# Will this change to a Trainium2 kernel pass its check?

The kernel runs 3 model parts in a row (beit, qwen317, starcoder3) on the 8 cores of one Trainium2 chip. It is written with Tile and Bass and kept as a source tree under src/, which a build step joins into one file. The check builds it, runs it in the instruction-level simulator with the race detector on, and compares the outputs with a reference. The source before the change passes.

## The change

~~~diff
--- a/src/beit/mlp.py
+++ b/src/beit/mlp.py
@@ -58,11 +58,12 @@
 def send(k, x, tiles, ends):
     for w in ends:
         k.nc.gpsimd.wait_ge(k.s.fw[w % 2], 2 * (w // 2) + 2)
-    exchange.scatter(k, x, tiles_of(k, "bgot", tiles), tiles_of(k, "bpart", tiles))
+    exchange.scatter(k, x, tiles_of(k, "bgot" if tiles[0] >= 3 else "blate", tiles), tiles_of(k, "bpart", tiles))
 def leave(k, at, x_in, tiles):
     t, n, o = k.t, at.n, own(k, tiles)
     for x in x_in:
         k.nc.tensor.wait_ge(k.s.got[x], 16)
-    sums = fold(k, n, [tiles_of(k, "bgot", (m,))[:, 0, :] for m in tiles], 8)
+    got = tiles_of(k, "bgot" if tiles[0] >= 3 else "blate", tiles)
+    sums = fold(k, n, [got[:, i, :] for i in range(len(tiles))], 8)
     return residual.add(k, at._replace(n=n + 1), n, sums, "ls_m", o.start, o.stop, t.by[:, o, :])
 
--- a/src/beit/plan.py
+++ b/src/beit/plan.py
@@ -11,14 +11,15 @@
     *stack(arena.BEIT_W, 0, 1, ("bqkv_w", [128, 3, 8, 128], BF), ("bo_w", [128, 1024], BF)),
     *stack(arena.BEIT_W + 8_192, 0, 4, ("bup_w", [128, 8, 512], BF), ("bdown_w", [128, 4, 1024], BF)),
     *stack(arena.ACTS, 0, 0, ("bx", [128, 5, 1024], BF), ("bh0", [128, 8, 640], BF), ("bxn", [128, 2, 1024], BF)),
-    *stack(arena.ACTS, 1, 5, ("bgot_r", [128, 3, 1024], BF)),
+    *stack(arena.ACTS, 1, 2, ("bgot_r", [128, 3, 1024], BF)),
+    *stack(6_144, 4, 7, ("blate", [128, 3, 1024], BF)),
     *stack(arena.ACTS + 6_144, 1, 2, ("bgot_l", [128, 2, 1024], BF)),
     *stack(arena.ACTS + 10_240, 1, 4, ("bhall_r", [128, 384, 8], BF)),
     *stack(arena.ACTS + 16_384, 1, 2, ("bhall_l", [128, 256, 8], BF)),
     *stack(arena.ACTS + 20_480, 1, 1, ("bpts", [128, 2, 640], BF), ("bmix", [128, 128], BF)),
     *stack(arena.ACTS + 24_576, 0, 4, ("bpart_r", [128, 3, 1024], BF)),
     *stack(arena.ACTS + 30_720, 0, 2, ("bpart_l", [128, 2, 1024], BF)),
-    *stack(arena.ACTS + 34_816, 0, 5, ("bxt", [128, 80, 8], F32)),
+    *stack(arena.ACTS + 34_816, 0, 7, ("bxt", [128, 80, 8], F32)),
     *stack(arena.ACTS + 37_376, 0, 4, ("bhs", [128, 80, 8], BF)),
     *stack(arena.ACTS + 38_656, 0, 1, ("bqkv", [128, 5, 384], BF), ("bqkt", [128, 3, 640], BF), ("bpos", [128, 2, 1152], BF), ("bp", [128, 2, 2, 640], BF)),
     *stack(arena.ACTS + 38_656, 2, 4, ("bhr", [128, 2, 512], BF), ("bhidt", [128, 2, 512], BF)),
@@ -51,6 +52,8 @@
     i = VECTORS.index(name)
     return (k.t.bvecf if f32 else k.t.bvec)[:, 8 * i:8 * i + 8]
 def tiles_of(k, name, tiles):
+    if name == "blate":
+        return k.t.blate[:]
     last = tiles[0] >= 3
     whole = getattr(k.t, f"{name}_{'l' if last else 'r'}")[:]
     size = whole.shape[1] // (2 if last else 3)
--- a/src/qwen317/plan.py
+++ b/src/qwen317/plan.py
@@ -15,7 +15,7 @@
            ("qp", [128, 4, 256], BF), ("qpts", [128, 2, 512], BF), ("qmix", [128, 2, 256], BF)),
     *stack(A + 62_720, 0, 3, ("qcg", [128, 2, 3, 128], F32), ("qsg", [128, 2, 3, 128], F32), ("qcs", [128, 2, 2, 64], BF), ("qg", [128, 2, 128], BF)),
     *stack(A + 62_720, 5, 9, ("qrows", [33, 3072], BF)),
-    *stack(6_400, 2, 3, ("qz", [128, 256, 8], BF)),
+    *stack(6_144, 2, 3, ("qz", [128, 256, 8], BF)),
     *stack(A + 42_752, 4, 5, ("qhall", [128, 256, 16], BF)),
     *stack(A + 50_944, 2, 5, ("qhs", [128, 32, 16], BF), ("qzs", [128, 32, 8], BF)),
     *stack(A + 52_480, 2, 6, ("qx", [128, 32, 16], F32)),
--- a/src/schedule.py
+++ b/src/schedule.py
@@ -25,8 +25,8 @@
             at = beit_front(k)
             at, turned = beit_handover(k, at)
             at, *before = qwen_attention(k, at, turned)
-            at, y0 = qwen_mlp(k, at, *before)
-            star_mlp(k, at, y0)
+            at = qwen_mlp(k, at, *before)
+            star_mlp(k, at)
             finish(k)
         with tc.If(nc.sync.partition_id() == 0):
             for i in range(2):
@@ -177,16 +177,13 @@
             if i == h == 0:
                 norm.table(k)
                 at = q_tok.enter_finish(k, at, 1, 14)
-                nc.gpsimd.wait_ge(s.got[14], 16)
-                b_mlp.send(k, 12, (0, 1, 2), [beit_down])
     at = q_mlp.down(k, at._replace(w=w + 2), 0, w + 1, 10)
     q_attn.send(k, 15, 0, (at.w - 2, at.w - 1))
-    at = b_mlp.leave(k, at, (12,), (0, 1, 2))
-    by_done, w = (s.nd, at.dve), at.w
+    nc.gpsimd.wait_ge(s.got[15], 16)
+    b_mlp.send(k, 12, (0, 1, 2), [beit_down])
+    w = at.w
     for h in range(2):
         q_mlp.block(k, w, w, 1, 0, h, 14)
-    at = rows(k, at, t.by[:], t.brows[:], by_done, (by_act, by_act))
-    y0 = (at.n - 2, at.n - 1)
     stream.issue(k, star.loads(k, 2, ((s.pw, 2 * w + 2),)))
     q_mlp.block(k, w + 1, w, 1, 1, 0, 14)
     norm.table(k)
@@ -202,12 +199,12 @@
     q_attn.send(k, 16, 1, (at.w - 2, at.w - 1))
     nc.gpsimd.wait_ge(s.pw, 2 * at.w)
     exchange.grant(k, 1)
-    return at, y0
+    return at
 def publish(k, x, y, out, ends):
     for n in ends:
         k.nc.gpsimd.wait_ge(k.s.fn[n % 4], n // 4 + 1)
     exchange.gather_rows(k, x, y[:, :].rearrange("(m r p) f -> m r p f", p=16, r=8), out)
-def star_mlp(k, at, y0):
+def star_mlp(k, at):
     nc, s, t = k.nc, k.s, k.t
     w = at.w
     for h in range(2):
@@ -228,7 +225,9 @@
     at = s_tok.arrive_finish(k, at, 1, 18)
     for i in (1, 2):
         at = s_mlp.down(k, at, 0, i, turned, 21 + i)
-    publish(k, 19, k.y[0], t.brows[:], y0)
+    at = b_mlp.leave(k, at, (12,), (0, 1, 2))
+    at = rows(k, at, t.by[:], t.brows[:], (s.nd, at.dve), (by_act, by_dve))
+    publish(k, 19, k.y[0], t.brows[:], (at.n - 2, at.n - 1))
     at = rows(k, at, t.qy[:], t.qrows[:32, :2048], y1_done, (by_act, by_dve))
     for n in (at.n - 4, at.n - 3):
         nc.scalar.wait_ge(s.fn[n % 4], n // 4 + 1)
--- a/src/starcoder3/plan.py
+++ b/src/starcoder3/plan.py
@@ -5,7 +5,7 @@
 A, Q = arena.ACTS, arena.QWEN_W
 ROWS = [
     *stack(14_848, 0, 9, ("srow", [1, 768], BF)),
-    *stack(6_144, 0, 9, ("pick", [33, 32], BF)),
+    *stack(17_664, 0, 9, ("pick", [33, 32], BF)),
     *stack(Q, 4, 7, ("sup0_w", [128, 16, 768], BF)),
     *stack(arena.BEIT_W + 12_288, 5, 7, ("sup1_w", [128, 8, 768], BF)),
     *stack(Q + 24_576, 6, 7, ("sdown_w", [128, 6, 3072], BF)),
~~~

## Review

The diff moves b_mlp.send and b_mlp.leave in src/schedule.py to later places and gives the received tiles a new home, blate, at offset 6,144 of stages 4 to 7. What stands ahead of and behind the moved calls in the schedule around the hunks?

~~~text
$ cat -n src/schedule.py | sed -n '150,229p'
150	        at = q_attn.mix(k, at, m, u + 2 * m)
151	        warm(k, at.n, 2)
152	        n = at.n - 1
153	        if m == 1:
154	            at = q_tok.enter_sum(k, at, 0, 10)
155	        if m == 0:
156	            for eng in (nc.scalar, nc.vector):
157	                for x in (5, 6):
158	                    eng.wait_ge(s.sent[x], 16)
159	        at = q_attn.project(k, at, m, n, 10 + m)
160	    done = (s.pw, 2 * at.w)
161	    at = q_tok.enter_finish(k, at, 0, 13)
162	    n = at.n
163	    at = b_mlp.up(k, at, 2, 4)
164	    b_mlp.activate(k, 4, n, before)
165	    at = mlp_down(k, at, 2, 4, n, 2)
166	    sent = at.w - 1
167	    return q_tok.enter_sum(k, at, 1, 11), done, sent
168	def qwen_mlp(k, at, attention_done, beit_down):
169	    nc, s, t = k.nc, k.s, k.t
170	    stream.issue(k, qwen.loads(k, 4, (s.got[13], 16)))
171	    stream.issue(k, star.loads(k, 0, (attention_done,)))
172	    stream.issue(k, star.loads(k, 1, ((s.got[15], 16),)))
173	    w = at.w
174	    for i in range(2):
175	        for h in range(2):
176	            q_mlp.block(k, w + i, w, 0, i, h, 13)
177	            if i == h == 0:
178	                norm.table(k)
179	                at = q_tok.enter_finish(k, at, 1, 14)
180	                nc.gpsimd.wait_ge(s.got[14], 16)
181	                b_mlp.send(k, 12, (0, 1, 2), [beit_down])
182	    at = q_mlp.down(k, at._replace(w=w + 2), 0, w + 1, 10)
183	    q_attn.send(k, 15, 0, (at.w - 2, at.w - 1))
184	    at = b_mlp.leave(k, at, (12,), (0, 1, 2))
185	    by_done, w = (s.nd, at.dve), at.w
186	    for h in range(2):
187	        q_mlp.block(k, w, w, 1, 0, h, 14)
188	    at = rows(k, at, t.by[:], t.brows[:], by_done, (by_act, by_act))
189	    y0 = (at.n - 2, at.n - 1)
190	    stream.issue(k, star.loads(k, 2, ((s.pw, 2 * w + 2),)))
191	    q_mlp.block(k, w + 1, w, 1, 1, 0, 14)
192	    norm.table(k)
193	    n = at.n
194	    at = s_tok.arrive_sum(k, q_tok.leave(k, at, 0, 15), 0, n)
195	    step = [at]
196	    def center():
197	        step[0] = s_tok.arrive_center(k, step[0], 0)
198	    q_mlp.block(k, w + 1, w, 1, 1, 1, 14, center)
199	    at = s_tok.arrive_finish(k, step[0]._replace(w=w + 2), 0, 17)
200	    stream.issue(k, star.loads(k, 3, ((s.pw, 2 * at.w), (s.got[17], 16))))
201	    at = q_mlp.down(k, at, 1, w + 1, 11)
202	    q_attn.send(k, 16, 1, (at.w - 2, at.w - 1))
203	    nc.gpsimd.wait_ge(s.pw, 2 * at.w)
204	    exchange.grant(k, 1)
205	    return at, y0
206	def publish(k, x, y, out, ends):
207	    for n in ends:
208	        k.nc.gpsimd.wait_ge(k.s.fn[n % 4], n // 4 + 1)
209	    exchange.gather_rows(k, x, y[:, :].rearrange("(m r p) f -> m r p f", p=16, r=8), out)
210	def star_mlp(k, at, y0):
211	    nc, s, t = k.nc, k.s, k.t
212	    w = at.w
213	    for h in range(2):
214	        s_mlp.block(k, w, 0, h, 17)
215	    turned = at.n
216	    at = s_mlp.turn(k, at._replace(w=w + 1), 0, w)
217	    norm.table(k)
218	    n = at.n
219	    at = s_tok.arrive_sum(k, q_tok.leave(k, at, 1, 16), 1, n)
220	    y1_done = (s.fn[n % 4], n // 4 + 1)
221	    for eng in (nc.scalar, nc.vector):
222	        for x in (15, 16):
223	            eng.wait_ge(s.sent[x], 16)
224	    nc.gpsimd.wait_ge(s.credit[1], 16)
225	    at = s_tok.arrive_center(k, at, 1)
226	    at = s_mlp.down(k, at, 0, 0, turned, 21)
227	    nc.gpsimd.wait_ge(s.sent[12], 16)
228	    at = s_tok.arrive_finish(k, at, 1, 18)
229	    for i in (1, 2):
~~~

Lines 180-189 show exchange 12 sent before q_mlp.down and left after it; the change puts the send behind got[15] and the leave after s_mlp.down. star.loads 3 (line 200) and exchange 12's sent wait (line 227) stay. What follows line 229, and who reads t.brows and the n counts there?

~~~text
$ cat -n src/schedule.py | sed -n '226,275p'
226	    at = s_mlp.down(k, at, 0, 0, turned, 21)
227	    nc.gpsimd.wait_ge(s.sent[12], 16)
228	    at = s_tok.arrive_finish(k, at, 1, 18)
229	    for i in (1, 2):
230	        at = s_mlp.down(k, at, 0, i, turned, 21 + i)
231	    publish(k, 19, k.y[0], t.brows[:], y0)
232	    at = rows(k, at, t.qy[:], t.qrows[:32, :2048], y1_done, (by_act, by_dve))
233	    for n in (at.n - 4, at.n - 3):
234	        nc.scalar.wait_ge(s.fn[n % 4], n // 4 + 1)
235	    nc.scalar.copy(t.qrows[:32, 2048:], t.qrows[:32, :1024]).then_inc(s.res2, 1)
236	    publish(k, 20, k.y[1], t.qrows[:32, :2048], range(at.n - 4, at.n))
237	    w = at.w
238	    for h in range(2):
239	        s_mlp.block(k, w, 1, h, 18)
240	    landed(k, nc.tensor, "sbias")
241	    nc.tensor.wait_ge(s.res2, 1)
242	    turned = at.n
243	    at = s_mlp.turn(k, at._replace(w=w + 1), 1, w)
244	    for i in range(3):
245	        at = s_mlp.down(k, at, 1, i, turned, 24 + i)
246	        at = s_tok.leave(k, at, 0, i, 21 + i, 27 + i)
247	    for i in range(3):
248	        at = s_tok.leave(k, at, 1, i, 24 + i, 30 + i)
~~~

Lines 229-236 show y0 used once, at line 231, and t.qrows written at 232-235 after it. b_mlp.send calls exchange.scatter, and qwen_mlp ends with exchange.grant(k, 1), as printed in the diff and line 204. How does src/common/exchange.py order the remote writes of a scatter and the credits that grant gives?

~~~text
$ cat -n src/common/exchange.py | sed -n '1,75p'
1	def scatter(k, x, out, in_):
2	    return k.nc.gpsimd.remote_dma_broadcast_einops(
3	        out, in_, remote_sem=k.s.got[x], local_sem=k.s.sent[x], rearrange="R (S p) m f -> S (R p) m f", sizes={"p": 16})
4	def gather(k, x, out, in_):
5	    return k.nc.gpsimd.remote_dma_broadcast_einops(
6	        out, in_, remote_sem=k.s.got[x], local_sem=k.s.sent[x], repeat="R p m f -> S p m R f")
7	def gather_rows(k, x, out, in_):
8	    return k.nc.gpsimd.remote_dma_broadcast_einops(
9	        out, in_, remote_sem=k.s.got[x], local_sem=k.s.sent[x], repeat="R (m p) f -> S m R p f", sizes={"p": 16})
10	def gather_tokens(k, x, out, in_):
11	    return k.nc.gpsimd.remote_dma_broadcast_einops(
12	        out, in_, remote_sem=k.s.got[x], local_sem=k.s.sent[x], repeat="R p f -> S (R p) f")
13	def grant(k, c):
14	    return k.nc.gpsimd.remote_sem_update_broadcast(remote_sem=k.s.credit[c], local_sem=k.s.credit_sent[c])
~~~

Lines 1-14 of src/common/exchange.py show a scatter writing remote memory with semaphores got and sent and no wait of its own, and grant raising credit; which exchanges wait on credits was not shown there. The diff puts blate at 6,144 up to 12,288. Which tiles does any plan place at absolute offsets near it, and where do arena constants and stages come from?

~~~text
$ grep -rnE 'stack\(|_W\b *=|ACTS *=|\*range\(|def stack|credit|stage\(' src
src/starcoder3/plan.py:7:    *stack(14_848, 0, 9, ("srow", [1, 768], BF)),
src/starcoder3/plan.py:8:    *stack(6_144, 0, 9, ("pick", [33, 32], BF)),
src/starcoder3/plan.py:9:    *stack(Q, 4, 7, ("sup0_w", [128, 16, 768], BF)),
src/starcoder3/plan.py:10:    *stack(arena.BEIT_W + 12_288, 5, 7, ("sup1_w", [128, 8, 768], BF)),
src/starcoder3/plan.py:11:    *stack(Q + 24_576, 6, 7, ("sdown_w", [128, 6, 3072], BF)),
src/starcoder3/plan.py:12:    *stack(A + 10_240, 5, 6, ("shall0", [128, 128, 24], BF)),
src/starcoder3/plan.py:13:    *stack(A + 24_576, 5, 7, ("shall1", [128, 128, 24], BF)),
src/starcoder3/plan.py:14:    *stack(A + 37_376, 5, 7, ("sx", [128, 32, 24], F32), ("shs", [128, 32, 24], BF)),
src/starcoder3/plan.py:15:    *stack(Q + 86_016, 6, 7, ("shr", [128, 2, 768], BF)),
src/starcoder3/plan.py:16:    *stack(A, 7, 7, ("spart", [128, 2, 3072], BF), ("shidt", [128, 2, 768], BF)),
src/starcoder3/plan.py:17:    *stack(A + 42_752, 7, 7, ("srows", [16, 6, 1024], BF)),
src/starcoder3/plan.py:18:    *stack(Q + 73_728, 7, 7, ("sgot", [128, 2, 3072], BF)),
src/starcoder3/plan.py:19:    *stack(arena.BEIT_W, 7, 7, *((f"sout{i}", [128, 1024], BF) for i in range(6))),
src/qwen317/plan.py:9:    *stack(4_096, 0, 9, ("qvec", [128, 80], BF), ("qvecf", [128, 80], F32), ("qms", [128, 2, 3], F32), ("qy", [128, 32, 16], BF)),
src/qwen317/plan.py:10:    *stack(arena.QWEN_W, 0, 3, ("qqkv_w", [128, 16, 512], BF), ("qo_w", [128, 2, 2048], BF)),
src/qwen317/plan.py:11:    *stack(arena.QWEN_W + 24_576, 0, 5, ("qgu_w", [128, 2, 16, 768], BF)),
src/qwen317/plan.py:12:    *stack(arena.QWEN_W + 73_728, 4, 5, ("qdown_w", [128, 6, 2048], BF)),
src/qwen317/plan.py:13:    *stack(arena.QWEN_W + 73_728, 2, 3, ("qn", [128, 2, 3, 128], F32), ("qsw", [128, 2, 3, 128], F32), ("qrot", [128, 2, 384], BF),
src/qwen317/plan.py:16:    *stack(A + 62_720, 0, 3, ("qcg", [128, 2, 3, 128], F32), ("qsg", [128, 2, 3, 128], F32), ("qcs", [128, 2, 2, 64], BF), ("qg", [128, 2, 128], BF)),
src/qwen317/plan.py:17:    *stack(A + 62_720, 5, 9, ("qrows", [33, 3072], BF)),
src/qwen317/plan.py:18:    *stack(6_400, 2, 3, ("qz", [128, 256, 8], BF)),
src/qwen317/plan.py:19:    *stack(A + 42_752, 4, 5, ("qhall", [128, 256, 16], BF)),
src/qwen317/plan.py:20:    *stack(A + 50_944, 2, 5, ("qhs", [128, 32, 16], BF), ("qzs", [128, 32, 8], BF)),
src/qwen317/plan.py:21:    *stack(A + 52_480, 2, 6, ("qx", [128, 32, 16], F32)),
src/qwen317/plan.py:22:    *stack(A + 16_384, 3, 6, ("qgot", [128, 2, 2048], BF)),
src/qwen317/plan.py:23:    *stack(A + 30_720, 3, 6, ("qpart0", [128, 2048], BF)),
src/qwen317/plan.py:24:    *stack(A + 6_144, 3, 6, ("qpart1", [128, 2048], BF)),
src/qwen317/plan.py:25:    *stack(arena.BEIT_W, 5, 5, ("qact", [128, 2, 768], F32), ("qhr", [128, 2, 768], BF), ("qhidt", [128, 2, 768], BF)),
src/schedule.py:43:        nc.gpsimd.wait_ge(s.credit_sent[c], 16)
src/schedule.py:77:    nc.gpsimd.wait_ge(s.credit[0], 16)
src/schedule.py:224:    nc.gpsimd.wait_ge(s.credit[1], 16)
src/common/arena.py:4:FIXED, BEIT_W, ACTS, QWEN_W = 0, 18_432, 43_008, 113_664
src/common/arena.py:5:def stack(offset, born, dies, *items):
src/common/consts.py:3:ROWS = stack(
src/common/consts.py:6:) + stack(13_824, 0, 9, ("zeros", [128, 512], BF))
src/common/exchange.py:14:    return k.nc.gpsimd.remote_sem_update_broadcast(remote_sem=k.s.credit[c], local_sem=k.s.credit_sent[c])
src/common/sems.py:21:        credit=many("credit", 6), credit_sent=many("credit_sent", 6),
src/beit/plan.py:8:    *stack(1_920, 0, 9, ("bvec", [128, 64], BF), ("bvecf", [128, 64], F32), ("lsbo", [128, 8], F32), ("lsbd", [128, 8], F32),
src/beit/plan.py:11:    *stack(arena.BEIT_W, 0, 1, ("bqkv_w", [128, 3, 8, 128], BF), ("bo_w", [128, 1024], BF)),
src/beit/plan.py:12:    *stack(arena.BEIT_W + 8_192, 0, 4, ("bup_w", [128, 8, 512], BF), ("bdown_w", [128, 4, 1024], BF)),
(57 lines in all)
~~~

The grep shows shall1 at A+24,576 from stage 5 (src/starcoder3/plan.py:13), the offset where the diff context has bpart_r, the source of exchange 12, until stage 4; credits 0 and 1 are waited on at src/schedule.py:77 and 224. What else does src/beit/plan.py place around 6,144 to 18,432 and at bxt, and how does tiles_of slice?

~~~text
$ cat -n src/beit/plan.py | sed -n '1,65p'
1	from concourse import bass
2	from src.common import arena
3	from src.common.arena import stack
4	from src.common.stream import by_features, by_rows
5	from src.common.types import BF, F32
6	VECTORS = ("g_a", "b_a", "b_o", "ls_a", "g_m", "b_m", "b_down", "ls_m")
7	ROWS = [
8	    *stack(1_920, 0, 9, ("bvec", [128, 64], BF), ("bvecf", [128, 64], F32), ("lsbo", [128, 8], F32), ("lsbd", [128, 8], F32),
9	           ("mx", [128, 4], F32), ("rs", [128, 4], F32), ("nsum", [128, 48], F32), ("nrstd", [128, 48], F32),
10	           ("bst", [128, 2, 2, 6], F32), ("bmv", [128, 5, 2], F32), ("brs", [128, 5], F32), ("brow", [1, 512], BF)),
11	    *stack(arena.BEIT_W, 0, 1, ("bqkv_w", [128, 3, 8, 128], BF), ("bo_w", [128, 1024], BF)),
12	    *stack(arena.BEIT_W + 8_192, 0, 4, ("bup_w", [128, 8, 512], BF), ("bdown_w", [128, 4, 1024], BF)),
13	    *stack(arena.ACTS, 0, 0, ("bx", [128, 5, 1024], BF), ("bh0", [128, 8, 640], BF), ("bxn", [128, 2, 1024], BF)),
14	    *stack(arena.ACTS, 1, 5, ("bgot_r", [128, 3, 1024], BF)),
15	    *stack(arena.ACTS + 6_144, 1, 2, ("bgot_l", [128, 2, 1024], BF)),
16	    *stack(arena.ACTS + 10_240, 1, 4, ("bhall_r", [128, 384, 8], BF)),
17	    *stack(arena.ACTS + 16_384, 1, 2, ("bhall_l", [128, 256, 8], BF)),
18	    *stack(arena.ACTS + 20_480, 1, 1, ("bpts", [128, 2, 640], BF), ("bmix", [128, 128], BF)),
19	    *stack(arena.ACTS + 24_576, 0, 4, ("bpart_r", [128, 3, 1024], BF)),
20	    *stack(arena.ACTS + 30_720, 0, 2, ("bpart_l", [128, 2, 1024], BF)),
21	    *stack(arena.ACTS + 34_816, 0, 5, ("bxt", [128, 80, 8], F32)),
22	    *stack(arena.ACTS + 37_376, 0, 4, ("bhs", [128, 80, 8], BF)),
23	    *stack(arena.ACTS + 38_656, 0, 1, ("bqkv", [128, 5, 384], BF), ("bqkt", [128, 3, 640], BF), ("bpos", [128, 2, 1152], BF), ("bp", [128, 2, 2, 640], BF)),
24	    *stack(arena.ACTS + 38_656, 2, 4, ("bhr", [128, 2, 512], BF), ("bhidt", [128, 2, 512], BF)),
25	    *stack(arena.ACTS + 56_064, 0, 0, ("bxr", [80, 1024], BF), ("bbias", [1, 384], BF)),
26	    *stack(12_288, 0, 0, ("bbiasf", [128, 384], F32)),
27	    *stack(arena.ACTS + 56_064, 1, 7, ("nx", [128, 512], F32), ("nsq", [128, 512], F32)),
28	    *stack(16_384, 2, 9, ("by", [128, 80, 8], BF)),
29	    *stack(arena.ACTS + 60_160, 5, 9, ("brows", [80, 1024], BF)),
30	]
31	def loads(k, part):
32	    ins, t = k.ins, k.t
33	    x = lambda m: (f"bx{m}", [(t.bx[:, m, :], ins["beit_x"][m * 128:m * 128 + 128, :])], None)
34	    if part == 0:
35	        yield x(0)
36	        yield x(1)
37	        for i, n in enumerate("qkv"):
38	            yield f"bw{n}", [(t.bqkv_w[:, i], ins[f"beit_w_{n}"].rearrange("(p j) n -> p j n", j=8))], None
39	        for m in range(2, 5):
40	            yield x(m)
41	        return
42	    yield "bxr", [(t.bxr[16 * m:16 * m + 16, :], ins["beit_x"][bass.ds(k.pid * 16 + m * 128, 16), :]) for m in range(5)], None
43	    rows = [ins["beit_pos_bias"][e:e + 1, 0:1152] for e in range(2)]
44	    yield "bpos", [(t.bpos[:, e, :], bass.AP(row.tensor, row.offset, [[1, 128], [1, 1152]])) for e, row in enumerate(rows)], None
45	    yield "bo_w", [(t.bo_w[:], ins["beit_w_o"][:, :])], None
46	def mlp_loads(k):
47	    ins, t = k.ins, k.t
48	    yield "bup_w", by_features(t.bup_w, ins["beit_w_up"], 0), None
49	    yield "bdown_w", by_rows(t.bdown_w, ins["beit_w_down"], 1024), None
50	def vec(k, name, f32=True):
51	    i = VECTORS.index(name)
52	    return (k.t.bvecf if f32 else k.t.bvec)[:, 8 * i:8 * i + 8]
53	def tiles_of(k, name, tiles):
54	    last = tiles[0] >= 3
55	    whole = getattr(k.t, f"{name}_{'l' if last else 'r'}")[:]
56	    size = whole.shape[1] // (2 if last else 3)
57	    a = tiles[0] - 3 * last
58	    return whole[:, a * size:(a + len(tiles)) * size, :]
~~~

The same grep shows tiles at fixed offsets in src/common/consts.py:3-6 and zeros at 13,824 there, near the new places 6,144 to 12,288 (blate) and 17,664 (pick). Which constants of src/common/consts.py cover those bytes, and until which stage?

~~~text
$ cat -n src/common/consts.py | sed -n '1,40p'
1	from src.common.arena import stack
2	from src.common.types import AX, BF, F32, OP
3	ROWS = stack(
4	    0, 0, 9, ("ident", [128, 128], BF), ("flip", [128, 128], BF), ("mask", [128, 128], BF), ("sel", [128, 16], BF),
5	    ("ones", [128, 128], F32), ("one", [1, 128], BF), ("eps", [128, 2], F32),
6	) + stack(13_824, 0, 9, ("zeros", [128, 512], BF))
7	def build(k):
8	    nc, s, t = k.nc, k.s, k.t
9	    for i, (m, value, pattern, base, op, fill) in enumerate((
10	        (t.ident, 1.0, [[-1, 128]], 0, OP.is_equal, 0.0),
11	        (t.flip, 1.0, [[1, 128]], -127, OP.is_equal, 0.0),
12	        (t.mask, 0.0, [[-1, 128]], 0, OP.is_ge, -1e30),
13	    )):
14	        nc.gpsimd.memset(m[:], value).then_inc(s.cp, 1)
15	        nc.gpsimd.wait_ge(s.cp, 2 * i + 1)
16	        nc.gpsimd.affine_select(
17	            out=m[:], in_=m[:], pattern=pattern, base=base, channel_multiplier=1, compare_op=op, fill=fill,
18	        ).then_inc(s.cp, 1)
19	    for e in range(2):
20	        nc.vector.memset(t.bqkt[64 - 64 * e:128 - 64 * e, e, :], 0.0)
21	    nc.vector.memset(t.pick[32:33, :], 1.0)
22	    nc.vector.memset(t.zeros[:], 0.0).then_inc(s.cd, 1)
23	    nc.vector.memset(t.ones[:], 1.0).then_inc(s.cd, 1)
24	    nc.vector.memset(t.one[:], 1.0).then_inc(s.cd, 1)
25	    nc.vector.memset(t.eps[:, 0:1], 1e-6).then_inc(s.cd, 1)
26	    nc.vector.memset(t.eps[:, 1:2], 1e-5).then_inc(s.cd, 1)
27	    nc.vector.wait_ge(s.cp, 2)
28	    with nc.allow_low_precision("each sum is of one 1 and seven 0"):
29	        nc.vector.tensor_copy(t.pick[:32, :], t.ident[:32, :32])
30	        nc.vector.tensor_reduce(t.sel[:], t.ident[:].rearrange("k (r p) -> k p r", p=16), axis=AX.X, op=OP.add).then_inc(s.cd, 1)
~~~

By ends at 16,384+1,280=17,664 where pick now starts, and blate ends at 6,144+6,144=12,288, below zeros at 13,824. The open hazard is bpart_r, read by exchange 12, against remote writes into shall1. In what order do the libraries run one engine's remote DMAs, and when do their semaphores rise?

~~~text
$ grep -rnE 'remote_dma_broadcast|remote_sem_update|remote_sem|FIFO|in order|same queue|same ring' docs
(library or docs, not printed)
~~~

docs/trainium-docs/engines/05-dma-engines.md:425-427 says a later descriptor of one queue on one DMA engine ends only after earlier ones have read, and that a DMA's data has landed once its completion semaphore has risen by the full increment; whether remote broadcasts share queues was not shown. Where does lib/concourse define the remote broadcast, the remote semaphore update and their order?

~~~text
$ grep -rnE 'def remote_dma_broadcast|def remote_sem_update|remote_sem_update_broadcast|remote_dma_broadcast_einops|local_sem.*(read|source|complet|arriv)' lib/concourse
(library or docs, not printed)
~~~

The grep pointed to lib/concourse/bass.py:789-867, tile.py:738-743 and open_sends.py:2; order between remote sends was not shown. Which library lines say whether a later remote broadcast or semaphore update arrives after earlier ones of its core have read their sources?

~~~text
$ grep -rnE '(remote|broadcast|rdma|RDMA|swdge|SWDGE|signal|send).*(in order|earlier|FIFO|same queue|same ring|overtak|after every|behind|prior)' lib/concourse
(library or docs, not printed)
~~~

The grep did not state the rule itself, but pointed to lib/concourse/kernels/custom_comms/quad_alltoall.py:170, a docstring line on a core's next signal and its own earlier transfers, and to bass_interp.py:1049. Does that docstring say that a signal such as credit[1], issued after exchange 12, arrives only once exchange 12 has read bpart_r?

~~~text
$ cat -n lib/concourse/kernels/custom_comms/quad_alltoall.py | sed -n '155,195p'
(library or docs, not printed)
~~~

Lines 166-172 of quad_alltoall.py do not decide it: for that collective they put a core's next signal on Pool behind the core's transfers, and they name no finished read. Which lines in src write shall1, and which wait on sent or give credits?

~~~text
$ grep -rnE 'shall|bpart|brows\b|exchange\.(gather|scatter|grant)|sent\[|\bgrant\(|def (leave|fold|add|rows|landed|arrive_finish|by_act|by_dve)|got\[12|psum\[|t\.bxt|residual\.add|tile_critical|qz\b' src
src/starcoder3/tokens.py:17:def arrive_finish(k, at, m, x):
src/starcoder3/tokens.py:22:    exchange.gather(k, x, spread((t.shall0, t.shall1)[m][:]), t.shs[:, own, :].rearrange("p (m t) c -> p m (t c)", t=16))
src/starcoder3/tokens.py:24:def leave(k, at, m, i, x_in, x_out):
src/starcoder3/tokens.py:41:    exchange.gather_tokens(k, x_out, getattr(t, f"sout{3 * m + i}")[:], t.srows[:, 3 * m + i, :])
src/starcoder3/mlp.py:15:    accumulate(k, bank, lambda j: (t.shall0, t.shall1)[m][:, :, j], lambda j: up_weight(k, j, cols), 24, t.srow[:, cols]).then_inc(s.pw, 1)
src/starcoder3/mlp.py:35:    exchange.scatter(k, x, t.sgot[:, m:m + 1, piece], t.spart[:, m:m + 1, piece])
src/starcoder3/plan.py:12:    *stack(A + 10_240, 5, 6, ("shall0", [128, 128, 24], BF)),
src/starcoder3/plan.py:13:    *stack(A + 24_576, 5, 7, ("shall1", [128, 128, 24], BF)),
src/qwen317/tokens.py:9:    exchange.gather(k, x, spread(t.qz[:]), t.qzs[:].rearrange("p (m t) c -> p m (t c)", t=16))
src/qwen317/tokens.py:27:    exchange.gather(k, x, spread(t.qhall[:])[:, m:m + 1], t.qhs[:, own, :].rearrange("p (m t) c -> p m (t c)", t=16))
src/qwen317/tokens.py:29:def leave(k, at, m, x_in):
src/qwen317/mlp.py:33:    nc.scalar.wait_ge(s.sent[sent], 16)
src/qwen317/mlp.py:34:    nc.vector.wait_ge(s.sent[sent], 16)
src/qwen317/plan.py:18:    *stack(6_400, 2, 3, ("qz", [128, 256, 8], BF)),
src/qwen317/attention.py:60:    exchange.scatter(k, x, k.t.qgot[:, m:m + 1, :], part(k, m)[:].unsqueeze(1))
src/qwen317/qkv.py:10:    accumulate(k, wide(k, w)[:, :512], lambda j: t.qz[:, m * 128:m * 128 + 128, j], lambda j: t.qqkv_w[:, j, :], 8).then_inc(s.pw, 2)
src/schedule.py:19:        done = {(k.s.end, 4): [v[:] for n, v in vars(t).items() if n[:4] != "sout" and n not in star.UNDER_OUT] + [psum[:, :]]}
src/schedule.py:23:        with tc.tile_critical(name="layers", done=done):
src/schedule.py:41:            nc.gpsimd.wait_ge(s.sent[x], 16)
src/schedule.py:43:        nc.gpsimd.wait_ge(s.credit_sent[c], 16)
src/schedule.py:76:    exchange.grant(k, 0)
src/schedule.py:158:                    eng.wait_ge(s.sent[x], 16)
src/schedule.py:188:    at = rows(k, at, t.by[:], t.brows[:], by_done, (by_act, by_act))
src/schedule.py:204:    exchange.grant(k, 1)
src/schedule.py:209:    exchange.gather_rows(k, x, y[:, :].rearrange("(m r p) f -> m r p f", p=16, r=8), out)
src/schedule.py:223:            eng.wait_ge(s.sent[x], 16)
src/schedule.py:227:    nc.gpsimd.wait_ge(s.sent[12], 16)
src/schedule.py:231:    publish(k, 19, k.y[0], t.brows[:], y0)
src/common/arena.py:23:    return k.psum[:, w % 2 * 1024:w % 2 * 1024 + 1024]
src/common/arena.py:26:    return k.psum[:, b * 512:b * 512 + 512]
src/common/stream.py:14:def landed(k, eng, *names):
src/common/evac.py:1:def by_act(k, out, bank, full, free):
src/common/evac.py:4:def by_dve(k, out, bank, full, free):
src/common/rows.py:2:def rows(k, at, y, out, ready, copies):
src/common/matmul.py:19:def fold(k, n, parts, chunks):
src/common/exchange.py:3:        out, in_, remote_sem=k.s.got[x], local_sem=k.s.sent[x], rearrange="R (S p) m f -> S (R p) m f", sizes={"p": 16})
src/common/exchange.py:6:        out, in_, remote_sem=k.s.got[x], local_sem=k.s.sent[x], repeat="R p m f -> S p m R f")
src/common/exchange.py:9:        out, in_, remote_sem=k.s.got[x], local_sem=k.s.sent[x], repeat="R (m p) f -> S m R p f", sizes={"p": 16})
src/common/exchange.py:12:        out, in_, remote_sem=k.s.got[x], local_sem=k.s.sent[x], repeat="R p f -> S (R p) f")
src/common/exchange.py:13:def grant(k, c):
(62 lines in all)
~~~

src/starcoder3/tokens.py:22 gathers shall1 remotely, and the one printed wait that names sent[12] is local, src/schedule.py:227; nothing printed restores got[12] before the grant at 204. fold's and residual.add's banks were not shown and stay open. Which order between DMAs of one queue does the race detector accept, according to docs?

~~~text
$ grep -rnE 'race detector|[Rr]ace.*(queue|DMA|remote|core)|happens.before|local_sem|sem_update_broadcast' docs
(library or docs, not printed)
~~~

The docs result did not show which queue order the race detector accepts. The broadcast queue order, the banks of fold and residual.add, and those waits inside tokens.py and mlp.py that no listing prints were not read and stay open. The remaining question is whether the check reports unordered accesses to bpart_r and shall1 once got[12] no longer stands ahead of credit[1].

## Verdict

1. The change sends exchange 12 after got[15], into blate, and moves leave with its Tensor wait on got[12] from line 184 to after line 230.
2. Placement: by ends at 16,384 + 128*80*8*2/128 = 17,664, where pick starts; pick's 64 bytes end below BEIT_W 18,432. blate covers 6,144 to 12,288, under zeros at 13,824; qz there dies in stage 3. bxt ends at A+37,376, where sx begins. These places are disjoint.
3. Deadlock: the new Pool wait on got[15] follows send 15 (line 183), so no cycle was seen.
4. y0 has one use, line 231, and is recomputed. Banks in fold and residual.add were not read: open, likely unharmed.
5. Heaviest risk: bpart_r (A+24,576, stages 0-4) is the source of exchange 12; shall1 (same offset, 6,144 bytes) is written on other cores by the gather at starcoder3/tokens.py:22. Before, Tensor waited got[12] ahead of the pw count that line 203 requires before grant (204), so all credits awaited at line 224 meant that each core had received its exchange 12 slices, hence the reads of bpart_r were over.
6. Now got[12] follows the grant and exchange 18. Line 227 covers the local send; got[16] and credit[1] follow send 12 in issue, with no printed completion wait. A remote write of shall1 can meet another core's unfinished read of bpart_r. Queue order may still cover it: open, but the likely outcome is a data race.

Forecast: data race.

## The check

~~~text
tile_stack_beit_qwen317_starcoder3.py: 33 modules, 1318 lines
E   concourse.bass_interp.WorkerRaceCondition: Worker process crashed during simulation: 1 (exit code 1), 2 (exit code 1), 3 (exit code 1), 4 (exit code 1), 5 (exit code 1), 6 (exit code 1), 7 (exit code 1), 8 (exit code 1)
E   Worker 1 raised bass_rust.RaceCondition: Multi-core race on timed_kernel/shall1_185: prior op issued by core 0, current op issued by core 3 (detected on core 0)
E   WRITE(timed_kernel/shall1_185) without proper synchronization with prior op READ(timed_kernel/bpart_r_128) that updates sent12 to 16, but this WRITE only waited on sent12 >= 0. The prior op reads the source of core 0's remote-DMA group 14: 8 of 8 directions arrived; core 0 semaphore 152: arrival value 2, this WRITE is ordered after 0; core 1 semaphore 152: arrival value 2, this WRITE is ordered after 0; core 7 semaphore 152: arrival value 2, this WRITE is ordered after 0; core 4 semaphore 152: arrival value 2, this WRITE is ordered after 0; core 2 semaphore 152: arrival value 2, this WRITE is ordered after 0; core 6 semaphore 152: arrival value 2, this WRITE is ordered after 0; core 3 semaphore 152: arrival value 2, this WRITE is ordered after 0; core 5 semaphore 152: arrival value 4, this WRITE is ordered after 0 (semaphore values counted in increments since the start of the program).
E   Prior Instruction I-2193 :  PL RemoteDMABroadcastHostgenTriggerAnt wait:S[fw0]>=26 out=[dt.bfloat16@timed_kernel/blate_122_set:[[3072, 128], [1, 3072]]] in=[dt.bfloat16@timed_kernel/bpart_r_128_set:[[3072, 128], [1, 3072]]] contiguous_bytes=6144 remote_sem=152 remote_sem_name=got12 local_sem_update=SyncUpdate(sync_type='semaphore', id=196, ant_name='sent12', update_mode='sem-add-imm', update_value=16, update_reg=None) src_stride_d=4194304 src_stride_i=262144 src_stride_j=0 dst_stride_s=4194304 dst_stride_i=262144 dst_stride_j=0 dim_i=16 dim_j=1 dst_shared=False cce=0 cce_dtype=0 replica_group_size=8 port_peer_only=False  layer=timed_kernel
E   Current Instruction I-2630 :  PL RemoteDMABroadcastHostgenTriggerAnt wait:S[nd]>=43 out=[dt.bfloat16@timed_kernel/shall1_185_set:[[3072, 128], [1, 3072]]] in=[dt.bfloat16@timed_kernel/shs_187_set+384:[[768, 128], [1, 384]]] contiguous_bytes=768 remote_sem=158 remote_sem_name=got18 local_sem_update=SyncUpdate(sync_type='semaphore', id=202, ant_name='sent18', update_mode='sem-add-imm', update_value=16, update_reg=None) src_stride_d=0 src_stride_i=262144 src_stride_j=0 dst_stride_s=768 dst_stride_i=262144 dst_stride_j=0 dim_i=128 dim_j=1 dst_shared=False cce=0 cce_dtype=0 replica_group_size=8 port_peer_only=False  layer=timed_kernel
E   Prior READ AP: PhysicalAccessPattern(ap=[[3072, 16], [1, 3072]], offset=0, dtype=dt.bfloat16, dynamic_ap_info=None, memref='timed_kernel/bpart_r_128', memsetref='timed_kernel/bpart_r_128_set', shape_register=None, bass_ap=None)
E   Current WRITE AP: PhysicalAccessPattern(ap=[[3072, 128], [1, 384]], offset=1152, dtype=dt.bfloat16, dynamic_ap_info=None, memref='timed_kernel/shall1_185', memsetref='timed_kernel/shall1_185_set', shape_register=None, bass_ap=None)
E   Shadow view of prior READ:501
E   Shadow view of current WRITE:1549
E   Prior Instruction Traceback:
E     File "test_sim_stack_beit_qwen317_starcoder3.py", line 1161, in test_tile_stack_beit_qwen317_starcoder3
E       _rtest()
E     File "test_sim_stack_beit_qwen317_starcoder3.py", line 867, in test_tile_stack_beit_qwen317_starcoder3
E       _ret = tile_stack_beit_qwen317_starcoder3_kernel(tc, ins, outs)
E     File "src/main.py:14, in tile_stack_beit_qwen317_starcoder3_kernel
E       schedule__run(tc, ins, outs)
E     File "src/schedule.py:28, in schedule__run
E       at = schedule__qwen_mlp(k, at, *before)
E     File "src/schedule.py:183, in schedule__qwen_mlp
E       beit_mlp__send(k, 12, (0, 1, 2), [beit_down])
E     File "src/beit/mlp.py:61, in beit_mlp__send
E       common_exchange__scatter(k, x, beit_plan__tiles_of(k, "bgot" if tiles[0] >= 3 else "blate", tiles), beit_plan__tiles_of(k, "bpart", tiles))
E     File "src/common/exchange.py:2, in common_exchange__scatter
E       return k.nc.gpsimd.remote_dma_broadcast_einops(
E     File "concourse/bass.py", line 830, in remote_dma_broadcast_einops
E   Current Instruction Traceback:
E     File "test_sim_stack_beit_qwen317_starcoder3.py", line 1161, in test_tile_stack_beit_qwen317_starcoder3
E       _rtest()
E     File "test_sim_stack_beit_qwen317_starcoder3.py", line 867, in test_tile_stack_beit_qwen317_starcoder3
E       _ret = tile_stack_beit_qwen317_starcoder3_kernel(tc, ins, outs)
E     File "src/main.py:14, in tile_stack_beit_qwen317_starcoder3_kernel
E       schedule__run(tc, ins, outs)
E     File "src/schedule.py:29, in schedule__run
E       schedule__star_mlp(k, at)
E     File "src/schedule.py:225, in schedule__star_mlp
E       at = starcoder3_tokens__arrive_finish(k, at, 1, 18)
E     File "src/starcoder3/tokens.py:22, in starcoder3_tokens__arrive_finish
E       common_exchange__gather(k, x, qwen317_tokens__spread((t.shall0, t.shall1)[m][:]), t.shs[:, own, :].rearrange("p (m t) c -> p m (t c)", t=16))
E     File "src/common/exchange.py:5, in common_exchange__gather
E       return k.nc.gpsimd.remote_dma_broadcast_einops(
E     File "concourse/bass.py", line 830, in remote_dma_broadcast_einops
E   (The other workers' errors are in this exception's `raised`, and on stderr.)
1 failed
~~~

## Finding the cause

The check answers the question: it reports a RaceCondition, core 3's exchange 18 write of shall1 (schedule.py:225) against core 0's exchange 12 read of bpart_r (line 183), unordered after sent12. Where do grant, the credit[1] wait and the sent[12] wait stand in the changed src/schedule.py, and what stands between them?

~~~text
$ cat -n src/schedule.py | sed -n '178,236p'
178	                norm.table(k)
179	                at = q_tok.enter_finish(k, at, 1, 14)
180	    at = q_mlp.down(k, at._replace(w=w + 2), 0, w + 1, 10)
181	    q_attn.send(k, 15, 0, (at.w - 2, at.w - 1))
182	    nc.gpsimd.wait_ge(s.got[15], 16)
183	    b_mlp.send(k, 12, (0, 1, 2), [beit_down])
184	    w = at.w
185	    for h in range(2):
186	        q_mlp.block(k, w, w, 1, 0, h, 14)
187	    stream.issue(k, star.loads(k, 2, ((s.pw, 2 * w + 2),)))
188	    q_mlp.block(k, w + 1, w, 1, 1, 0, 14)
189	    norm.table(k)
190	    n = at.n
191	    at = s_tok.arrive_sum(k, q_tok.leave(k, at, 0, 15), 0, n)
192	    step = [at]
193	    def center():
194	        step[0] = s_tok.arrive_center(k, step[0], 0)
195	    q_mlp.block(k, w + 1, w, 1, 1, 1, 14, center)
196	    at = s_tok.arrive_finish(k, step[0]._replace(w=w + 2), 0, 17)
197	    stream.issue(k, star.loads(k, 3, ((s.pw, 2 * at.w), (s.got[17], 16))))
198	    at = q_mlp.down(k, at, 1, w + 1, 11)
199	    q_attn.send(k, 16, 1, (at.w - 2, at.w - 1))
200	    nc.gpsimd.wait_ge(s.pw, 2 * at.w)
201	    exchange.grant(k, 1)
202	    return at
203	def publish(k, x, y, out, ends):
204	    for n in ends:
205	        k.nc.gpsimd.wait_ge(k.s.fn[n % 4], n // 4 + 1)
206	    exchange.gather_rows(k, x, y[:, :].rearrange("(m r p) f -> m r p f", p=16, r=8), out)
207	def star_mlp(k, at):
208	    nc, s, t = k.nc, k.s, k.t
209	    w = at.w
210	    for h in range(2):
211	        s_mlp.block(k, w, 0, h, 17)
212	    turned = at.n
213	    at = s_mlp.turn(k, at._replace(w=w + 1), 0, w)
214	    norm.table(k)
215	    n = at.n
216	    at = s_tok.arrive_sum(k, q_tok.leave(k, at, 1, 16), 1, n)
217	    y1_done = (s.fn[n % 4], n // 4 + 1)
218	    for eng in (nc.scalar, nc.vector):
219	        for x in (15, 16):
220	            eng.wait_ge(s.sent[x], 16)
221	    nc.gpsimd.wait_ge(s.credit[1], 16)
222	    at = s_tok.arrive_center(k, at, 1)
223	    at = s_mlp.down(k, at, 0, 0, turned, 21)
224	    nc.gpsimd.wait_ge(s.sent[12], 16)
225	    at = s_tok.arrive_finish(k, at, 1, 18)
226	    for i in (1, 2):
227	        at = s_mlp.down(k, at, 0, i, turned, 21 + i)
228	    at = b_mlp.leave(k, at, (12,), (0, 1, 2))
229	    at = rows(k, at, t.by[:], t.brows[:], (s.nd, at.dve), (by_act, by_dve))
230	    publish(k, 19, k.y[0], t.brows[:], (at.n - 2, at.n - 1))
231	    at = rows(k, at, t.qy[:], t.qrows[:32, :2048], y1_done, (by_act, by_dve))
232	    for n in (at.n - 4, at.n - 3):
233	        nc.scalar.wait_ge(s.fn[n % 4], n // 4 + 1)
234	    nc.scalar.copy(t.qrows[:32, 2048:], t.qrows[:32, :1024]).then_inc(s.res2, 1)
235	    publish(k, 20, k.y[1], t.qrows[:32, :2048], range(at.n - 4, at.n))
236	    w = at.w
~~~

The trace names src/starcoder3/tokens.py:22 as the write of shall1, with a printed wait on nd of 43 or more. What does arrive_finish in src/starcoder3/tokens.py wait for on Pool ahead of its gather?

~~~text
$ cat -n src/starcoder3/tokens.py | sed -n '1,42p'
1	from src.common import exchange, norm
2	from src.common.arena import wide
3	from src.common.evac import by_act, by_dve
4	from src.common.types import OP
5	from src.qwen317.plan import vec
6	from src.qwen317.tokens import spread
7	def arrive_sum(k, at, m, n):
8	    nc, s, t = k.nc, k.s, k.t
9	    own = slice(16 * m, 16 * m + 16)
10	    nc.gpsimd.wait_ge(s.fn[n % 4], n // 4 + 1)
11	    nc.gpsimd.tensor_copy(t.sx[:, own, 16:], t.qy[:, own, :8]).then_inc(s.res, 1)
12	    nc.vector.tensor_copy(t.sx[:, own, :16], t.qy[:, own, :]).then_inc(s.nd, 1)
13	    nc.vector.wait_ge(s.res, m + 1)
14	    return norm.ln_sum(k, at._replace(dve=at.dve + 1), t.sx[:, own, :])
15	def arrive_center(k, at, m):
16	    return norm.ln_center(k, at, k.t.sx[:, 16 * m:16 * m + 16, :], 3072)
17	def arrive_finish(k, at, m, x):
18	    nc, s, t = k.nc, k.s, k.t
19	    own = slice(16 * m, 16 * m + 16)
20	    at = norm.ln_finish(k, at, vec(k, "starcoder3_g_m"), vec(k, "starcoder3_b_m"), 3072, 1, t.shs[:, own, :])
21	    nc.gpsimd.wait_ge(s.nd, at.dve)
22	    exchange.gather(k, x, spread((t.shall0, t.shall1)[m][:]), t.shs[:, own, :].rearrange("p (m t) c -> p m (t c)", t=16))
23	    return at
24	def leave(k, at, m, i, x_in, x_out):
25	    nc, s, t, w = k.nc, k.s, k.t, at.w
26	    nc.tensor.wait_ge(s.fw[w % 2], 2 * (w // 2))
27	    for last in (False, True):
28	        if last:
29	            nc.tensor.wait_ge(s.got[x_in], 16)
30	        for h in range(2):
31	            bank = wide(k, w)[:16, 512 * h:512 * h + 512]
32	            cols = slice(1024 * i + 512 * h, 1024 * i + 512 * h + 512)
33	            if last:
34	                nc.tensor.matmul(bank, t.sel[:], t.sgot[:, m, cols], start=False, stop=True).then_inc(s.pw, 1)
35	            else:
36	                nc.tensor.matmul(bank, t.pick[:, 16 * m:16 * m + 16], t.qrows[:, cols], start=True, stop=False)
37	    for h in range(2):
38	        half = slice(512 * h, 512 * h + 512)
39	        (by_act if h else by_dve)(k, t.srows[:, 3 * m + i, half], wide(k, w)[:16, half], (s.pw, 2 * w + 1 + h), s.fw[w % 2])
40	    nc.gpsimd.wait_ge(s.fw[w % 2], 2 * (w // 2) + 2)
41	    exchange.gather_tokens(k, x_out, getattr(t, f"sout{3 * m + i}")[:], t.srows[:, 3 * m + i, :])
42	    return at._replace(w=w + 1)
~~~

The grep of src showed at src/schedule.py:41 a loop that waits on sent and at line 43 one that waits on credit_sent. Which exchanges does that loop await on Pool at the end, and does it count exchange 12 among them, which matters if the sent[12] wait is moved?

~~~text
$ cat -n src/schedule.py | sed -n '14,80p'
14	    base = -(-nc.sbuf_base // 32) * 32
15	    with nc.sbuf_tensor("arena", [128, arena.SBUF // 2], BF), nc.psum_tensor("psum", [128, 4096], F32) as psum:
16	        t = arena.place(nc, base, consts.ROWS + beit.ROWS + qwen.ROWS + star.ROWS)
17	        k = SimpleNamespace(tc=tc, nc=nc, ins=ins, outs=outs, s=sems.take(tc), t=t, psum=psum, load={}, dmas=0)
18	        k.y = [nc.dram_tensor(f"y{i}", list(outs[i].shape), BF) for i in range(2)]
19	        done = {(k.s.end, 4): [v[:] for n, v in vars(t).items() if n[:4] != "sout" and n not in star.UNDER_OUT] + [psum[:, :]]}
20	        done |= {(k.s.got[21], 16): [getattr(t, n)[:] for n in star.UNDER_OUT]}
21	        done |= {(k.s.got[19 + i], 16): [k.y[i][:, :]] for i in range(2)}
22	        done |= {(k.s.got[27 + i], 16): [getattr(t, f"sout{i}")[:]] for i in range(6)}
23	        with tc.tile_critical(name="layers", done=done):
24	            begin(k)
25	            at = beit_front(k)
26	            at, turned = beit_handover(k, at)
27	            at, *before = qwen_attention(k, at, turned)
28	            at = qwen_mlp(k, at, *before)
29	            star_mlp(k, at)
30	            finish(k)
31	        with tc.If(nc.sync.partition_id() == 0):
32	            for i in range(2):
33	                nc.sync.dma_start(outs[i][:, :], k.y[i][:, :])
34	            for m in range(2):
35	                for i in range(3):
36	                    nc.sync.dma_start(outs[2][128 * m:128 * m + 128, 1024 * i:1024 * i + 1024], getattr(t, f"sout{3 * m + i}")[:])
37	def finish(k):
38	    nc, s = k.nc, k.s
39	    for x in range(33):
40	        if x not in (7, 9):
41	            nc.gpsimd.wait_ge(s.sent[x], 16)
42	    for c in range(2):
43	        nc.gpsimd.wait_ge(s.credit_sent[c], 16)
44	    for eng in (nc.tensor, nc.scalar, nc.vector, nc.gpsimd):
45	        eng.drain().then_inc(s.end, 1)
46	def begin(k):
47	    nc, s, t = k.nc, k.s, k.t
48	    stream.issue(k, beit.loads(k, 0))
49	    vectors.load(k, nc.scalar, s.vec, t.bvec, [f"beit_{n}" for n in beit.VECTORS[:2]])
50	    for i, n in enumerate("qkv"):
51	        nc.scalar.dma_start(t.bbias[:, i * 128:i * 128 + 128], k.ins[f"beit_b_{n}"][:].unsqueeze(0)).then_inc(s.vec, 16)
52	    norm.table(k)
53	    consts.build(k)
54	    nc.tensor.wait_ge(s.cp, 2)
55	    nc.tensor.wait_ge(s.cd, 6)
56	    warm(k, 0, 20)
57	    vectors.load(k, nc.gpsimd, s.vec2, t.bvec[:, 16:], [f"beit_{n}" for n in beit.VECTORS[2:]])
58	    nc.gpsimd.dma_start(t.brow[:], k.ins["beit_b_up"][:].unsqueeze(0)).then_inc(s.vec2, 16)
59	    vectors.load(k, nc.gpsimd, s.vec2, t.qvec, qwen.VECTORS)
60	    qwen.small(k, nc.gpsimd)
61	    nc.gpsimd.dma_start(t.srow[:], k.ins["starcoder3_b_up"][:].unsqueeze(0)).then_inc(s.vec2, 16)
62	    k.pid = nc.sync.partition_id()
63	    stream.issue(k, beit.loads(k, 1))
64	    stream.issue(k, qwen.loads(k, 0))
65	    stream.issue(k, beit.mlp_loads(k))
66	    stream.issue(k, qwen.loads(k, 1, (s.got[3], 16)))
67	    stream.issue(k, qwen.loads(k, 2, (s.got[8], 16)))
68	    stream.issue(k, qwen.loads(k, 3))
69	def beit_front(k):
70	    nc, s, t = k.nc, k.s, k.t
71	    at, turned = b_qkv.run(k, At())
72	    b_qkv.vectors(k)
73	    tables.vectors(k)
74	    at = b_res.start(k, at)
75	    nc.gpsimd.wait_ge(s.pn, at.n)
76	    exchange.grant(k, 0)
77	    nc.gpsimd.wait_ge(s.credit[0], 16)
78	    b_attn.ready(k, turned)
79	    return b_attn.run(k, at, (3, 4, 0, 1, 2), {3: (0, (3,)), 4: (1, (4,)), 2: (2, (0, 1, 2))}, {})
80	def beit_handover(k, at):
~~~

tokens.py:21 shows a single Pool wait, on nd, ahead of the gather; finish at schedule.py:39-41 awaits sent for x in range(33) except 7 and 9, so 12 is counted again. Line 224 asks for sent[12] after the grant at 201. Does the check pass once each core awaits it before the grant?

The message names core 3's exchange 18 (src/schedule.py:225, src/starcoder3/tokens.py:22) writing shall1 on core 0 while core 0's exchange 12 (line 183) may still read bpart_r, which lies at the same A+24,576. The write is ordered after sent12 >= 0 where 16 is needed, and after got12 at 0 on the cores that received it. Line 224 awaits sent[12] of the writing core alone. Before the change, Tensor awaited got[12] in leave ahead of the pw count that Pool awaits at line 200, so the credits of line 201, awaited at 221, carried that order. The change moved leave to line 228, behind both, so credit[1] is now given without regard to exchange 12.

~~~diff
--- a/src/schedule.py
+++ b/src/schedule.py
@@ -198,6 +198,7 @@
     at = q_mlp.down(k, at, 1, w + 1, 11)
     q_attn.send(k, 16, 1, (at.w - 2, at.w - 1))
     nc.gpsimd.wait_ge(s.pw, 2 * at.w)
+    nc.gpsimd.wait_ge(s.sent[12], 16)
     exchange.grant(k, 1)
     return at
 def publish(k, x, y, out, ends):
@@ -221,7 +222,6 @@
     nc.gpsimd.wait_ge(s.credit[1], 16)
     at = s_tok.arrive_center(k, at, 1)
     at = s_mlp.down(k, at, 0, 0, turned, 21)
-    nc.gpsimd.wait_ge(s.sent[12], 16)
     at = s_tok.arrive_finish(k, at, 1, 18)
     for i in (1, 2):
         at = s_mlp.down(k, at, 0, i, turned, 21 + i)
~~~

The race on shall1 and bpart_r should disappear, because each core then gives credit[1] after its own exchange 12 has finished reading, and exchange 18 follows the credits of the cores. The late leave and blate stay as the change placed them. The check likely passes; the unread banks in fold and residual.add remain the main doubt.

~~~text
tile_stack_beit_qwen317_starcoder3.py: 33 modules, 1318 lines
Relative error of output 0 in the simulator: 3.371e-03
Relative error of output 1 in the simulator: 4.970e-03
Relative error of output 2 in the simulator: 5.536e-03
1 passed
~~~

The fix was run again with one part left out at a time (lines of the changed kernel):
- src/schedule.py:201: needed; without it: E   concourse.bass_interp.WorkerRaceCondition: Worker process crashed during simulation: 1 (exit code 1), 2 (exit code 1), 3 (exit code 1), 4 (exit code 1), 5 (exit code 1), 6 (exit code 1), 7 (exit c
- src/schedule.py:224: not needed, the check passes without it.

What is left of the fix, which passes:

~~~diff
--- a/src/schedule.py
+++ b/src/schedule.py
@@ -198,6 +198,7 @@
     at = q_mlp.down(k, at, 1, w + 1, 11)
     q_attn.send(k, 16, 1, (at.w - 2, at.w - 1))
     nc.gpsimd.wait_ge(s.pw, 2 * at.w)
+    nc.gpsimd.wait_ge(s.sent[12], 16)
     exchange.grant(k, 1)
     return at
 def publish(k, x, y, out, ends):
~~~

## Why

The changed kernel fails with a RaceCondition: core 3's exchange 18 writes shall1 (src/starcoder3/tokens.py:22), unordered after core 0's exchange 12 reading bpart_r at the same offset, A+24,576. Before, leave's Tensor wait on got[12] was traced ahead of Pool's pw wait and grant(k, 1); the change moved leave behind exchange 18. The remaining sent[12] wait covers the writing core's own send. With a sent[12] wait before the grant, each core gives credit[1], awaited before exchange 18, after its own read; that run passed, and without the wait a WorkerRaceCondition came again. No run isolates the old got[12] path.

In these runs, a wait on exchange 12 traced before grant(k, 1), on got[12] or sent[12], went with a pass, and a sent[12] wait only after the credit[1] wait with a race.

Read before the verdict: src/schedule.py:150-229, src/schedule.py:226-275, src/common/exchange.py:1-75, src/beit/plan.py:1-65, src/common/consts.py:1-40, lib/concourse/kernels/custom_comms/quad_alltoall.py:155-195.
